# Will this change to a Trainium2 kernel pass its check?

The kernel runs 3 model parts in a row (bitnet, griffin, tinyllama) on the 8 cores of one Trainium2 chip. It is written with Tile and Bass and kept as a source tree under src/, which a build step joins into one file. The check builds it, runs it in the instruction-level simulator with the race detector on, and compares the outputs with a reference. The source before the change passes.

## The change

~~~diff
--- a/src/bitnet/attend.py
+++ b/src/bitnet/attend.py
@@ -71,6 +71,7 @@
         if i in (2, 5, 7):
             j = (2, 5, 7).index(i)
             k.marks["mix"] = k.ex.gather(k.ex.view("ex_a", OWN)[:, :, PARTS[j]], k.ar.sb("b_mix")[:, PARTS[j]])
+            k.marks[f"mix{j}"] = k.ex.last
     def score(i):
         us[i].score()
         weave.fill()
--- a/src/bitnet/out.py
+++ b/src/bitnet/out.py
@@ -16,6 +16,7 @@
         nc.vector.tensor_tensor(x2[j], ps[j][:], res[j], ALU.add)
         nc.vector.tensor_scalar(x2g[j], x2[j], k.cols.col("b_gm", j), None, ALU.mult)
         k.marks[f"x2_{j}"] = k.ex.gather(landing[:, :, PARTS[j]], x2g[j])
+        k.marks[f"sx2_{j}"] = k.ex.last
         nc.scalar.activation(sq[j], x2[j], ACT.Square)
     def pairs(j):
         w = ar.sb("b_wo")[:, :, j * P : j * P + P] if j < 2 else ar.sb("b_wox")
--- a/src/bitnet/qkv.py
+++ b/src/bitnet/qkv.py
@@ -13,6 +13,7 @@
         nc.vector.tensor_scalar(own[:m, :, b, :], src, ar.sb("b_stat")[:m, 3 + b : 4 + b], None, ALU.mult)
     for s in range(2):
         k.marks["kv"] = k.ex.gather(landing(k, s), own[:, s].rearrange("p b n -> p (b n)"))
+        k.marks[f"kv{s}"] = k.ex.last
 def landing(k, s):
     return k.ex.view("ex_b", 3 * KV_OWN, s * 8 * 3 * KV_OWN)
 def pick(k):
--- a/src/common/exchange.py
+++ b/src/common/exchange.py
@@ -21,8 +21,13 @@
         sem = self.free.pop(0)
         inc = self.cc.remote_dma_broadcast_einops(every, mine, remote_sem=sem, **pattern)
         sent = self.cc.last_trigger
+        self.last = sem
         self.cc.wait_inc(sem, inc, acquire=[every])
         return sent
+    def probe(self, sem):
+        with self.tc.tile_critical(done={}):
+            for i in range(1, 9):
+                self.tc.nc.tensor.wait_ge(sem.sem, 2 * i)
     def gather(self, every, mine):
         return self._send(every, mine, repeat="R p f -> S p R f")
     def scatter(self, every, mine):
--- a/src/griffin/enter.py
+++ b/src/griffin/enter.py
@@ -13,6 +13,7 @@
     norms.partial_sums(nc, ar, part, [ar.sb("g_sq")[:, at]], "g_stat")
     k.ex.stack(ar.sb("ex_p1")[:, at], part)
     k.marks["y0"] = k.ex.gather(k.ex.view("ex_b", OWN)[:, :, at], ar.sb("g_xg")[:, at])
+    k.marks[f"sy0_{j}"] = k.ex.last
 def rstd_sum(k):
     norms.rstd_sum(k.nc, k.ar, [k.ar.sb("ex_p1")[:, j * T : j * T + T] for j in range(2)], k.ar.sb("g_col")[:, 16:18], T, D, EPS, "g_stat")
 def rstd_spread(k):
--- a/src/griffin/gates.py
+++ b/src/griffin/gates.py
@@ -35,4 +35,5 @@
     nc.vector.tensor_tensor(mine[:, j * TH : (j + 1) * TH], trail[:, tokens(h)], ar.sb("g_side")[:, j, tokens(h)], ALU.mult)
     if j == 1:
         k.marks[f"g_{h}"] = k.ex.gather(k.ex.view("ex_a", OWN)[:, :, slot(h)], mine)
+        k.marks[f"sg_{h}"] = k.ex.last
 
--- a/src/schedule.py
+++ b/src/schedule.py
@@ -57,6 +57,8 @@
     weave.rest()
     weave.add(qkv.queries(k, 2))
     qkv.pick(k)
+    k.ex.probe(k.marks["kv0"])
+    k.ex.probe(k.marks["kv1"])
     weave.fill(2)
     qkv.turn_keys(k)
     rotate_second()
@@ -67,7 +69,11 @@
     k.stream.fine = True
     k.stream.run("b_wgu2", after="mix")
     consts.warm(k.nc, k.ar, "warm7", 6)
+    for j in range(3):
+        k.ex.probe(k.marks[f"mix{j}"])
     out.run(k)
+    k.ex.probe(k.marks["sx2_0"])
+    k.ex.probe(k.marks["sx2_1"])
     k.stream.run("b_wd", "b_wdt", "b_wdx", "b_wdtx", after="x2_1")
     up.pack_tails(k)
     consts.warm(k.nc, k.ar, "warm4", 2)
@@ -77,6 +83,8 @@
     down.run(k, enter.ready)
     k.stream.run("g_wo", after="y0")
     k.nc.scalar.preload_act_table(ACT.Gelu_apprx_tanh)
+    k.ex.probe(k.marks["sy0_0"])
+    k.ex.probe(k.marks["sy0_1"])
 def griffin(k):
     for h in range(2):
         proj.run(k, h)
@@ -86,6 +94,7 @@
         gates.run(k, h)
     k.stream.run("g_wd", after="g_1")
     for h in range(2):
+        k.ex.probe(k.marks[f"sg_{h}"])
         g_out.run(k, h)
     k.stream.run("t_k", "t_wk1", "t_wv", "t_wq", "t_v", after="x2b_1")
     down.rows(k)
~~~

## Review

The diff adds a method probe to src/common/exchange.py that makes the tensor engine wait on a semaphore taken from self.free at values 2, 4 up to 16. How does this file create, free and reuse those semaphores, and how does _send count their increments?

~~~text
$ cat -n src/common/exchange.py | sed -n '1,60p'
1	from src.common.arena import Item
2	from src.common.dims import BF, CORES, F32, GROUPS, P
3	from src.common.stages import LAST, LOAD
4	SENDS = 40
5	BUFFERS = {"ex_a": (P, 9216, BF), "ex_b": (P, 9216, BF), "ex_t": (48, 2560, BF), "ex_p0": (CORES, 320, F32), "ex_p1": (CORES, 512, F32)}
6	ITEMS = [Item(n, (p, c), t, LOAD, LAST) for n, (p, c, t) in BUFFERS.items()]
7	class Exchange:
8	    def __init__(self, tc, stack, arena):
9	        self.tc, self.scope, self.ar = tc, stack, arena
10	        self.bufs = [arena.sb(n)[:] for n in BUFFERS]
11	    def claim(self, buf):
12	        self.bufs.append(buf)
13	    def open(self):
14	        self.cc = self.scope.enter_context(self.tc.collective(replica_groups=GROUPS, shared_outs=self.bufs, sems=SENDS))
15	        self.free = list(self.cc.sems)
16	    def view(self, name, width, at=0, rows=None):
17	        buf = self.ar.sb(name)
18	        n = buf.shape[0] if rows is None else rows
19	        return buf[:n, at : at + CORES * width].rearrange("p (r f) -> p r f", r=CORES)
20	    def _send(self, every, mine, **pattern):
21	        sem = self.free.pop(0)
22	        inc = self.cc.remote_dma_broadcast_einops(every, mine, remote_sem=sem, **pattern)
23	        sent = self.cc.last_trigger
24	        self.cc.wait_inc(sem, inc, acquire=[every])
25	        return sent
26	    def gather(self, every, mine):
27	        return self._send(every, mine, repeat="R p f -> S p R f")
28	    def scatter(self, every, mine):
29	        return self._send(every, mine, rearrange="R p S f -> S p R f")
30	    def stack(self, every, mine):
31	        return self._send(every, mine, repeat="R p f -> S (R p) f")
~~~

Each _send pops its own semaphore from a list built from cc.sems with SENDS = 40, lines 15 and 21, and these lines put none back; the value of inc is not shown. Where in lib do remote_dma_broadcast_einops, wait_inc and the collective's sems get defined and counted?

~~~text
$ grep -rnE 'remote_dma_broadcast_einops|def wait_inc|def collective|remote_sem|last_trigger|def tile_critical' lib/concourse
(library or docs, not printed)
~~~

The list showed remote_dma_broadcast_einops in bass.py line 811, collective in custom_comms/integration.py line 7088 and tile_critical in tile_rust.pyi line 849; it was cut before the count of inc was shown. What do the pages in docs say of wait_inc, of collective semaphores and of raw waits inside tile_critical?

~~~text
$ grep -rnE 'tile_critical|wait_inc|remote_sem|semaphore race|tc\.collective|inc_expected' docs
(library or docs, not printed)
~~~

docs/trainium-docs/programming-models/02-tile.md lines 118 to 140 say that a critical body is raw. For a section without done=, the page names work for which the body's engines normally wait on entering; each wait_inc on a collective's sems is among it, if Tile has scheduled it ahead of the section in the same context. The text splits by done=. With done={} as in probe, what does the page say the engine waits for at entry and exit, and what of raw waits on collective sems?

~~~text
$ cat -n docs/trainium-docs/programming-models/02-tile.md | sed -n '110,165p'
(library or docs, not printed)
~~~

The earlier docs list left open how many increments a receiver sees per sending core. Does tile_rust.pyi hold the collective's sems, its wait_inc, or any clear of those semaphores?

~~~text
$ grep -rnE 'def wait_inc|remote_sem_inc|sem_clear|\.sems\b|MonotonicSemaphore|class .*Collective|def clear' lib/concourse/tile_rust.pyi
(library or docs, not printed)
~~~

The body of probe touches no tensor. The grep found only a loop clear in tile_rust.pyi line 825, no collective semaphores. Which duties does the page leave to the kernel, including section placement on an engine?

~~~text
$ cat -n docs/trainium-docs/programming-models/02-tile.md | sed -n '166,215p'
(library or docs, not printed)
~~~

Probe waits at 2, 4 up to 16 while eight cores may increment one semaphore. What do docs and the detector's rules say of a wait that different increments can meet?

~~~text
$ grep -rnE '[Ss]emaphore race|SemaphoreRace|semaphore_race|different increments|unordered increment|ambiguous' lib/concourse
(library or docs, not printed)
~~~

Item 10 at line 177 of 02-tile.md asks that a done= section get a NoSync add_manual_dep on every ordinary instruction ahead of it for which its body waits; without that the section may overtake the code and hang. For code above the section in the same iteration, a no_sync_barrier placed right before the section can be used instead; its reach ends at the innermost block, If or Switch arm, loop, pipelined stage or TileContext that holds the section. The lib grep showed a SemaphoreRace class at race_detector.pyi line 42 without its rule. Does src order the tensor queue or use other critical sections or raw waits, and where is free used?

~~~text
$ grep -rnE 'manual_schedule|tile_critical|wait_ge|no_sync_barrier|issue_after|add_manual_dep|\.free|TileContext|priority|wait_critical' src
src/schedule.py:117:    with k.tc.manual_schedule():
src/common/rank0.py:17:        self.sem = self.k.ex.free.pop(0)
src/common/stream.py:37:        with tc.tile_critical(done={(sem, 16 * len(pieces)): [tile[:]]}) as section:
src/common/order.py:6:    tc.add_manual_dep(_inst(later), _inst(earlier).name, info, reason=reason)
src/common/exchange.py:15:        self.free = list(self.cc.sems)
src/common/exchange.py:21:        sem = self.free.pop(0)
src/common/pipeline.py:13:        with self.k.tc.tile_critical(done={(sems[e], n): whole for e, n in counts.items() if n}):
src/common/pipeline.py:17:                    nc.tensor.wait_ge(sems[engine], count)
src/common/pipeline.py:22:                (nc.scalar if by_act(i) else nc.vector).wait_ge(sems["pe"], i + 1)
src/common/pipeline.py:37:                engines[e].wait_ge(self.sems[other], n)
src/common/pipeline.py:41:        with self.k.tc.tile_critical(done=done):
~~~

SemaphoreRace at race_detector.pyi line 42 came without its rule. Which documentation lines state when the race detector reports a wait that unordered increments can meet, as probe's values 2 to 16 may be?

~~~text
$ grep -rnE '[Rr]ace detector|SemaphoreRace|[Ss]emaphore.*(races|race )|partial (count|value)|intermediate value' docs
(library or docs, not printed)
~~~

src/schedule.py line 117 opens manual_schedule without engines, and its page says each engine then keeps the written order, which bears on the hang of item 10; other sections in src/common sit in stream.py and pipeline.py. The docs lines gave no SemaphoreRace rule. What does race_detector.pyi around SemaphoreRace say of a wait at an intermediate count?

~~~text
$ cat -n lib/concourse/race_detector.pyi | sed -n '30,109p'
(library or docs, not printed)
~~~

The grep over src showed manual_schedule at src/schedule.py line 117, which keeps the written order on all engines. The place of each probe among the calls that send is not yet read. Does schedule.py trace every gather before its probe, inside that region?

~~~text
$ cat -n src/schedule.py | sed -n '35,114p'
35	    k.cols.load("rows", "rows")
36	def tables_of_all(k):
37	    rates.columns(k)
38	    proj.zero_pad(k)
39	    proj.tap_matrices(k)
40	    tables.rotation(k)
41	    tables.masks(k)
42	    tables.zero_queries(k)
43	def bitnet(k):
44	    start(k)
45	    k.cols.turn("rows0", "warm7")
46	    norm_in.stats(k)
47	    norm_in.turn_x(k)
48	    norm_in.rstd(k)
49	    qkv.kv(k)
50	    later_columns(k)
51	    k.stream.run("b_wox", "b_wgu0", "b_wgu1", after="kv")
52	    norm_in.rope_tables(k)
53	    weave = Weave()
54	    weave.add(qkv.queries(k, 0))
55	    *second, rotate_second = qkv.queries(k, 1)
56	    weave.add(second)
57	    weave.rest()
58	    weave.add(qkv.queries(k, 2))
59	    qkv.pick(k)
60	    weave.fill(2)
61	    qkv.turn_keys(k)
62	    rotate_second()
63	    norm_in.residual(k)
64	    k.cols.turn("rows1", "b_s")
65	    attend.run(k, weave)
66	    k.cols.turn("rows", "b_s")
67	    k.stream.fine = True
68	    k.stream.run("b_wgu2", after="mix")
69	    consts.warm(k.nc, k.ar, "warm7", 6)
70	    out.run(k)
71	    k.stream.run("b_wd", "b_wdt", "b_wdx", "b_wdtx", after="x2_1")
72	    up.pack_tails(k)
73	    consts.warm(k.nc, k.ar, "warm4", 2)
74	    up.run(k)
75	    k.stream.run("g_wu", "g_wy", "g_wr", "g_wi", after="hid_2")
76	    tables_of_all(k)
77	    down.run(k, enter.ready)
78	    k.stream.run("g_wo", after="y0")
79	    k.nc.scalar.preload_act_table(ACT.Gelu_apprx_tanh)
80	def griffin(k):
81	    for h in range(2):
82	        proj.run(k, h)
83	    k.nc.scalar.preload_act_table(ACT.Exp)
84	    k.stream.run("g_wm", "g_wg", after="u_0")
85	    for h in range(2):
86	        gates.run(k, h)
87	    k.stream.run("g_wd", after="g_1")
88	    for h in range(2):
89	        g_out.run(k, h)
90	    k.stream.run("t_k", "t_wk1", "t_wv", "t_wq", "t_v", after="x2b_1")
91	    down.rows(k)
92	    for h in range(2):
93	        g_up.run(k, h)
94	        if h == 1:
95	            down.send(k)
96	        g_down.project(k, h)
97	    t_load.double_keys(k)
98	    g_down.collect(k, 0, lambda k, j: None)
99	    g_down.rows(k, 0)
100	    cache.turn_keys(k, range(6))
101	    g_down.collect(k, 1, t_enter.ready)
102	    cache.turn_keys(k, range(6, 12))
103	    k.stream.run("t_wo", after="y1")
104	    k.sinks[0].store(k.outs[0])
105	    k.nc.scalar.preload_act_table(ACT.Exp)
106	def tinyllama(k):
107	    t_enter.mine(k)
108	    t_qkv.run(k)
109	    g_down.rows(k, 1)
110	    g_down.send(k)
111	    k.sinks[1].store(k.outs[1])
112	    t_attend.run(k)
113	    t_out.send_mix(k)
114	    t_out.project(k)
~~~

schedule.py lines 49 to 89 call qkv.kv, attend.run, out.run, down.run and gates.run, each before the probes that the diff inserts for its own gathers, so the written order puts those sends first; race_detector.pyi gave no SemaphoreRace rule. Does tile.py say how a collective's sems count, who clears or subtracts them, and whether a partial count from several senders may be waited for?

~~~text
$ grep -rnE 'any sender|each sender|different (sender|core|increment)|partial|decrement|[Mm]onotonic|wait_inc|sems\b.*(zero|clear|reset|count|value)|SemaphoreRace' lib/concourse/tile.py
(library or docs, not printed)
~~~

The tile.py lines mentioned monotonic semaphores and wait_inc slots but did not show whether a partial count from several senders may be waited for, nor the clear at exit. Those points stay open and are weighed as open. Does the check report the partial waits of probe as a semaphore race?

## Verdict

1. The change keeps the semaphores of some gathers in k.marks and adds probe, in which the tensor engine waits on it at 2, 4 up to 16 inside tile_critical(done={}).
2. Before, exchange.py line 24 was the wait shown for a send: wait_inc for the whole inc. It stays.
3. Reuse: lines 15 and 21 pop a semaphore per send, rank0.py line 17 pops one, and the grep for .free over src showed no line that returns one. A second gather on the same semaphore is closed.
4. Deadlock: item 10 of 02-tile.md warns that a done= section without the dependencies or barrier it asks for may run ahead of the code its waits need and hang. schedule.py line 117 opens manual_schedule without engines, so each engine keeps the written order, and the probes are written behind the calls that send. The hang is unlikely, though the value of inc was not read, so a total of 16 is open.
5. Memory: probe touches no tile, so it moves no bytes and removes no wait.
6. Greatest risk: values 2 to 14 are partial counts of a semaphore that likely takes increments from eight cores. Nothing read orders these increments among themselves, so a different core's increment can meet each of those waits. The mix probes stand before out.run, so likely no earlier full wait covers them. The detector has a SemaphoreRace class, but its rule was not read, nor the clear at exit. Both are open; the first likely fires.

Forecast: semaphore race.

## The check

~~~text
tile_stack_bitnet_griffin_tinyllama.py: 45 modules, 1689 lines
E   concourse.bass_interp.WorkerRaceCondition: Worker process crashed during simulation: 1 (exit code 1), 4 (exit code 1), 7 (exit code 1), 8 (exit code 1)
E   Worker 1 raised bass_rust.SemaphoreRace: core 6 (I-461) increments semaphore 116:collective_0_88 from 2 to 4 and is ordered neither after PE (I-594)'s wait for it >= 2 nor after core 0 (I-461) (incremented it to 2), which that wait counted: on hardware it may land first and be what that wait saw instead.
E   (The other workers' errors are in this exception's `raised`, and on stderr.)
1 failed
~~~

## Finding the cause

The check answered the question: it reports SemaphoreRace, naming PE (I-594)'s wait for >= 2 and increments from cores 0 and 6 by 2 each. The probe loop makes that wait. Does a single wait for the full count of 16 order the tensor engine after all eight increments and clear the report?

The message names semaphore 116, collective_0_88, on core 0: core 0 raised it to 2, core 6 raised it from 2 to 4, and the tensor engine's I-594 waits for >= 2. The two senders named each add 2 to a semaphore of the kind popped by _send in src/common/exchange.py, and the message says that core 6's increment is not ordered after core 0's. The added loop in probe, for i in range(1, 9) with wait_ge(sem.sem, 2 * i), waits at 2 to 14 before all have arrived, so which increments meet such a wait can depend on the order of arrival. The existing wait_inc counts the whole inc. With eight senders adding 2 each, 8 * 2 = 16 is the one value in that loop which needs every increment, and the waits below it are the ambiguous ones.

~~~diff
--- a/src/common/exchange.py
+++ b/src/common/exchange.py
@@ -26,8 +26,7 @@
         return sent
     def probe(self, sem):
         with self.tc.tile_critical(done={}):
-            for i in range(1, 9):
-                self.tc.nc.tensor.wait_ge(sem.sem, 2 * i)
+            self.tc.nc.tensor.wait_ge(sem.sem, 16)
     def gather(self, every, mine):
         return self._send(every, mine, repeat="R p f -> S p R f")
     def scatter(self, every, mine):
~~~

The SemaphoreRace report should go away, since a wait for 16 can be met only when all eight increments of 2 have landed. The probes keep their places on the tensor engine, and the check likely passes. The remaining risk is the unread clear of the semaphores at the end of the collective.

~~~text
tile_stack_bitnet_griffin_tinyllama.py: 45 modules, 1688 lines
Relative error of output 0 in the simulator: 5.188e-03
Relative error of output 1 in the simulator: 6.729e-03
Relative error of output 2 in the simulator: 6.807e-03
1 passed
~~~

## Why

The added probe in src/common/exchange.py made the tensor engine wait on a gather's semaphore at 2, 4 and so on up to 16. The first run raised SemaphoreRace on semaphore 116, collective_0_88: core 6's increment from 2 to 4 was ordered neither after PE (I-594)'s wait for >= 2 nor after core 0's increment to 2, so either could have met that wait. One wait for 16 in place of the loop was the only edit, and the next run passed. It removed the waits at 2 to 14 together, so the runs do not isolate them, and the message does not say which gather owned the semaphore. In these runs, waits for partial counts of a gather's semaphore, raised by cores in no fixed order, failed, while waits for its whole count held.

Read before the verdict: src/common/exchange.py:1-60, docs/trainium-docs/programming-models/02-tile.md:110-165, docs/trainium-docs/programming-models/02-tile.md:166-215, lib/concourse/race_detector.pyi:30-109, src/schedule.py:35-114.
